# Will this change to a Trainium2 kernel pass its check?

The kernel runs 4 model parts in a row (falcon, t5enc, olmo, t5dec) on the 8 cores of one Trainium2 chip. It is written with Tile and Bass and kept as a source tree under src/, which a build step joins into one file. The check builds it, runs it in the instruction-level simulator with the race detector on, and compares the outputs with a reference. The source before the change passes.

## The change

~~~diff
--- a/src/common/psum.py
+++ b/src/common/psum.py
@@ -11,7 +11,8 @@
 def columns_of_row(nc, out, row, one, **how):
     n = row.shape[1]
     for k in range(n):
-        accumulate(nc, out[:, k : k + 1], [(row[:, k, :], one)], start=k == 0, stop=k == n - 1, **how)
+        last = accumulate(nc, out[:, k : k + 1], [(row[:, k, :], one)], start=k == 0, stop=k == n - 1, **how)
+    return last
 def transposes(nc, out, blocks, ident):
     for n, block in enumerate(blocks):
         last = nc.tensor.transpose(out[:, n, :], block, ident)
--- a/src/falcon/plan.py
+++ b/src/falcon/plan.py
@@ -12,7 +12,7 @@
     h_in=108,
     w_o=32,
     mix_in=48,
-    h2=64,
+    h2=64, ga_ba_raw=64,
     x2=80,
     mix_src=88,
     x=0, xn=8, h=16, w_qkv=124, v=148, ka=153, qa=161, pt=169, mix=181, junk=182,
--- a/src/falcon/project.py
+++ b/src/falcon/project.py
@@ -26,7 +26,7 @@
         src = cut_in(x[:], P)
         if chunks < KD:
             src = src[:, :, bass.ds((k.rank_on(nc.vector) % (KD // chunks)) * chunks, chunks)]
-        nc.vector.tensor_scalar(xn[:], src, mv[:, 0:1], rs[:], ALU.subtract, ALU.mult)
+        return nc.vector.tensor_scalar(xn[:], src, mv[:, 0:1], rs[:], ALU.subtract, ALU.mult)
     cost = 0.75 if chunks == KD else 0.07 + chunks * P / 2000.0
     return xn, k.op(f"norm{tag}", {"dve": (cost, norm)}, [ready], prio, scope=scope)
 def plan_turn(k, tag, xn, normed, dst, gains, prio, ways):
--- a/src/falcon/start.py
+++ b/src/falcon/start.py
@@ -2,11 +2,12 @@
 from concourse import bass
 from src.common.base import ACTF, ALU, F32, P, cut_in, flat
 from src.common.constants import causal
-from src.common.norms import in_runs, on_all
+from src.common.norms import on_all
+from src.common.ordering import follow
 from src.common.planner import Later, mm_us
-from src.common.psum import accumulate, affine, idle
+from src.common.psum import accumulate, affine, columns_of_row, idle
 from src.common.stream import Load
-from src.falcon.config import HC, KD, T
+from src.falcon.config import D, HC, KD, T
 def plan_start(k):
     nc, op = k.nc, k.op
     k.ident = k.const.ident
@@ -17,14 +18,24 @@
     )
     k.ready_ident = op("ident", {"pool": (0.7, k.const.make_first)}, prio=0)
     k.ready_pid_act = op("pid_act", {"act": (2.3, lambda: k.rank_on(nc.scalar))}, prio=-1)
-    op("warm_up", {"pe": (7.0, lambda: warm_up(18))}, [k.ready_ident], prio=-1)
+    op("warm_up", {"pe": (5.8, lambda: warm_up(15))}, [k.ready_ident], prio=-1)
     pid = op("pid_dve", {"dve": (2.0, lambda: k.rank_on(nc.vector))}, prio=-1)
-    raw = k.tile("ga_ba_raw", [P, 2, KD])
+    raw = k.tile("ga_ba_raw", [1, 2, D])
     ab = k.tile("ga_ba", [P, 2, KD], F32)
+    one = k.tile("one", [1, 1])
+    turned = Later(lambda: k.psum("pv", (P, 2 * KD), name="ga_ba_t"))
     def rows():
-        return [Load(raw[:, i, :], in_runs(k.ins[name][:]), [raw[:]]) for i, name in enumerate(("g_a", "b_a"))]
-    loaded = k.load("ga_ba", 0.1, rows, prio=0.12)
-    c = op("ga_ba", {"dve": (0.1, lambda: nc.vector.tensor_copy(ab[:], raw[:]))}, [loaded], 0.1)
+        nc.gpsimd.memset(one[:], 1.0)
+        return [Load(raw[:, i, :], k.ins[name][:].unsqueeze(0), [raw[:]]) for i, name in enumerate(("g_a", "b_a"))]
+    def turn():
+        out = turned.open()
+        for i in range(2):
+            row = raw[:, i, :].rearrange("o (p k) -> o k p", k=KD)
+            last = columns_of_row(nc, out[:, KD * i : KD * i + KD], row, one[:])
+        return last
+    loaded = k.load("ga_ba", 0.01, rows, prio=0.05)
+    t = op("turn_ga_ba", {"pe": (2.1, turn)}, [loaded], 0.1, opens="pv")
+    c = op("ga_ba", {"dve": (0.15, lambda: nc.vector.tensor_copy(flat(ab[:]), turned[:]))}, [t], 0.1, closes=[t])
     k.put_vectors(("g_a", "b_a"), flat(ab[:]), KD, c)
     for tag, n in (("q", 4), ("h", 8)):
         own = k.tile("ga_ba_" + tag, [P, 2, n], F32)
@@ -37,13 +48,17 @@
     nc, op = k.nc, k.op
     k.ka = k.tile("ka", [P, 2, 2, T])
     k.qa = k.tile("qa", [P, 2, 2, T])
-    def zero_ka(n):
-        return lambda: nc.gpsimd.memset(k.ka[:, n // 4, n // 2 % 2, n % 2 * T // 2 : (n % 2 + 1) * T // 2], 0.0)
+    def zero_ka(n, behind):
+        def emit():
+            inst = nc.gpsimd.memset(k.ka[:, n // 4, n // 2 % 2, n % 2 * T // 2 : (n % 2 + 1) * T // 2], 0.0)
+            for one in behind:
+                follow(k.tc, inst.ins, one.last.ins, "the port of SBUF")
+        return emit
     def zero_qa(pair):
         src = k.ident[:].unsqueeze(1).broadcast_to((P, 2 * T // P, P))
         dst = k.qa[:, pair, :, :].rearrange("p e (a b) -> p (e a) b", b=P)
         return lambda: nc.scalar.activation(dst, src, ACTF.Copy, scale=0.0)
-    piece = lambda n, deps: op(f"zero_ka{n}", {"pool": (0.46, zero_ka(n))}, [k.ready_ident, *deps], prio=0.7)
+    piece = lambda n, deps: op(f"zero_ka{n}", {"pool": (0.46, zero_ka(n, deps))}, [k.ready_ident, *deps], prio=0.7)
     k.zeroed = [piece(n, []) for n in range(4)]
     k.zeroed += [op(f"zero_qa{n}", {"act": (1.9, zero_qa(n))}, [k.ready_ident], prio=0.1) for n in range(2)]
     k.zero_rest = lambda after: k.zeroed.extend(piece(n, [after]) for n in range(4, 8))
--- a/src/falcon/tokens.py
+++ b/src/falcon/tokens.py
@@ -53,7 +53,7 @@
         return k.turned
     at = normalize(0, (("s0", "dve"), ("s1", "act")))
     pace = k.stats[0][1]
-    load_local(1, 1, 0.2, pace)
+    load_local(1, 1, 0.37, pace)
     for n in (1, 2):
         plan_loads_qkv(k, n, pace)
     k.keep_warm("warm_k", 2, [k.turned], 19.9)
@@ -61,7 +61,7 @@
     k.load_vectors(("b_k", "b_q", "b_v"), "s1", k.ready_ident, at[KD - 1], 0.5, 0.9)
     turned = normalize_share("q", 4, k.h_mid, 0.6, at[0], 11.0)
     plan_alibi(k, after=turned)
-    project(0, at, after=k.keep_warm("warm_q", 4, [turned], 0.6))
+    project(0, at)
     at = normalize(1, (("pv", "dve"), ("pv", "act")), after=turned)
     project(1, at)
     normalize_share("h", 8, k.h_in, 2.5, at[0], 15.0)
~~~

## Review

The diff places ga_ba_raw at 64 next to h2 in src/falcon/plan.py and reshapes it to one partition of 2 times D. What unit does this table use, and which tiles cover 64 onwards?

~~~text
$ cat -n src/falcon/plan.py | sed -n '1,70p'
1	from src.common.arena import places
2	from src.common.base import F32, KB, P, flat
3	from src.common.exchange import Block
4	from src.common.handover import Rows
5	from src.common.plan import TOP
6	from src.falcon.config import D, DC, KD, NS
7	HEAP = (189, 201.875)
8	SPAN = (0, TOP)
9	PLACES = places(dict(
10	    w_up0=92, w_up1=108,
11	    x_late=92,
12	    h_in=108,
13	    w_o=32,
14	    mix_in=48,
15	    h2=64,
16	    x2=80,
17	    mix_src=88,
18	    x=0, xn=8, h=16, w_qkv=124, v=148, ka=153, qa=161, pt=169, mix=181, junk=182,
19	    w_up2=0, w_up3=16, w_down1=124, w_down2=140, recv=156, part=168, rest=181,
20	))
21	BANKS = dict(acc=(0, 1), s0=(2,), s1=(3,), st=(4,), pv=(6, 7))
22	SLOTS = range(NS)
23	ATTENTION = Block(
24	    ["q", "h", *(f"{kind}{s}" for kind in ("mix", "st", "h2_") for s in SLOTS)], groups=["q", "h", "late", "h2"]
25	)
26	def down_order(s):
27	    if s < NS - 1:
28	        return [(i, 0, DC) for i in (1, 2, 3, 0)]
29	    others = lambda lo, n: [(i, lo, n) for i in (1, 2, 3)]
30	    own = [(0, lo, P) for lo in range(0, DC, P)]
31	    return [*others(0, 256), own[0], *others(256, 128), *others(384, 128), *own[1:]]
32	def down_tags(s):
33	    return "acc s0 acc s1".split() if s < NS - 1 else "acc s0 acc s1 acc s0 acc pv pv s0 acc s1 acc".split()
34	DOWN = Block(
35	    [f"part{s}_{i}_{lo}" if i else f"rows{s}.{lo}" for s in SLOTS for i, lo, _ in down_order(s)],
36	    groups=["parts", "rows"],
37	)
38	def attention_landings(k):
39	    k.h_mid = k.tile("h_mid", [P, 8, KD // 4 * P], at="h", plus=8 * KB)
40	    k.h_in = k.tile("h_in", [P, 8, KD // 2 * P])
41	    k.mix_in = k.several("mix_in", NS, [P, 8, 2, P])
42	    k.h2 = k.several("h2", NS, [P, 4, 4, P])
43	    k.st2 = k.several("st2", NS, [P, 4, 6], F32)
44	    return [t[:] for t in (k.h_mid, k.h_in, *k.mix_in, *k.h2, *k.st2)]
45	def down_landings(k):
46	    k.landed = k.several("rows", NS, [P, 8, DC], at="w_o")
47	    k.own_rows = [*k.several("own_rows", NS - 1, [P, DC], at="mix_src"), k.landed[NS - 1][:, 0, :]]
48	    k.rows = Rows([flat(t[:]) for t in k.landed[: NS - 1]], 2, D)
49	    k.recv = k.several("recv", NS, [P, 3, DC])
50	    return [t[:] for t in (*k.recv, *k.landed)]
~~~

The table gives tile names offsets that likely are kilobytes, and h2 at 64 is listed at line 42 and line 44 among attention_landings, so a remote core likely writes there. That raises a hazard: ga_ba_raw sharing bytes with a landing of an exchange. Where is attention_landings called, and in what order against plan_start?

~~~text
$ grep -rnE 'attention_landings|ATTENTION\b|def several|def places|def tile\b|zero_rest|plan_start|\.h2\b|"x2"|ga_ba_raw|"w_o"' src
src/common/arena.py:58:    def tile(self, name, shape, dtype=BF16, at=None, plus=0, bufs=1):
src/common/arena.py:64:    def several(self, name, n, shape, dtype=BF16, at=None):
src/common/arena.py:98:def places(kib):
src/t5dec/config.py:21:        "w_o": cols,
src/olmo/config.py:24:        "w_o": (None, ALL),
src/olmo/oproj.py:24:        ps = s.x2ps[i, q] = s.bank(b, [P, 4, P], F32, "x2")
src/olmo/tiles.py:110:    s.stream.load([Load(s.wo[:], s.ins["w_o"].rearrange("(h e) n -> e h n", e=E))], depth=DEPTH)
src/falcon/tokens.py:60:    k.zero_rest(k.x_done[0])
src/falcon/config.py:17:        "w_o": (None, DIE), "b_o": (DIE,),
src/falcon/start.py:10:def plan_start(k):
src/falcon/start.py:22:    raw = k.tile("ga_ba_raw", [P, 2, KD])
src/falcon/start.py:49:    k.zero_rest = lambda after: k.zeroed.extend(piece(n, [after]) for n in range(4, 8))
src/falcon/mlp.py:35:            return lambda: [(w(d), k.h2[s][:, d // 4, d % 4, :]) for d in range(KD)]
src/falcon/plan.py:23:ATTENTION = Block(
src/falcon/plan.py:38:def attention_landings(k):
src/falcon/plan.py:42:    k.h2 = k.several("h2", NS, [P, 4, 4, P])
src/falcon/plan.py:44:    return [t[:] for t in (k.h_mid, k.h_in, *k.mix_in, *k.h2, *k.st2)]
src/falcon/plan.py:46:    k.landed = k.several("rows", NS, [P, 8, DC], at="w_o")
src/falcon/oproj_ln2.py:12:    k.w_o = k.several("w_o", 8, [P, 2, DC])
src/falcon/oproj_ln2.py:19:            return [Load(k.w_o[i][:], k.ins["w_o"][bass.ds(row, FC), :].rearrange("(f p) n -> p f n", p=P))]
src/falcon/oproj_ln2.py:27:        x2 = k.tile(f"x2_{s}", [P, DC], F32, at="x2", plus=s * 2 * KB)
src/falcon/oproj_ln2.py:64:            affine(nc, "act", k.h2[s][:, 0, i, :], tp[:, i, :], k.column("g_m", i), k.column("b_m", i))
src/falcon/oproj_ln2.py:68:    send = lambda: share_in_die(k.ex, f"h2_{s}", k.h2[s], ALL_ENGINES, "h2")
src/falcon/kernel.py:9:from src.falcon.plan import ATTENTION, BANKS, DOWN, HEAP, PLACES, SPAN, attention_landings, down_landings
src/falcon/kernel.py:10:from src.falcon.start import plan_start, plan_zero_scores
src/falcon/kernel.py:21:    k.ex.open(ATTENTION, attention_landings(k))
src/falcon/kernel.py:22:    plan_start(k)
src/t5enc/config.py:23:        "w_o": (None, ALL),
src/t5enc/plan.py:75:ATTENTION = """
src/t5enc/tiles.py:39:    e.w_o = t("w_o", [P, KT_D, DC])
src/t5enc/tiles.py:83:    w_o = e.ins["w_o"][:, :].rearrange("(r p j) n -> p r j n", p=P, j=2)
src/t5enc/kernel.py:11:    ATTENTION, FEED_FORWARD, FREE_BANK, HAND_OVER, HAND_OVER_BANKS, O_BANK, PT_BANKS, SCORE_BANKS, SETS, START,
src/t5enc/kernel.py:43:    run_script(ATTENTION, attention_steps(e))
~~~

The grep showed src/falcon/kernel.py:21 opening ATTENTION with attention_landings(k) ahead of plan_start at line 22, where start.py:22 makes ga_ba_raw; src/common/arena.py:58, 64 and 98 define tile, several and places. What does kernel.py set up around lines 21 and 22, and which other planning steps follow?

~~~text
$ cat -n src/falcon/kernel.py | sed -n '1,60p'
1	from src.common.arena import in_bytes
2	from src.common.base import P
3	from src.common.planner import PlannedLayer
4	from src.common.sections import Relay
5	from src.falcon.attention import plan_attention, plan_exchange_mix
6	from src.falcon.config import NB, NS
7	from src.falcon.mlp import plan_down, plan_load_w_down, plan_load_w_up, plan_up
8	from src.falcon.oproj_ln2 import plan_ln2, plan_loads_o, plan_o_proj
9	from src.falcon.plan import ATTENTION, BANKS, DOWN, HEAP, PLACES, SPAN, attention_landings, down_landings
10	from src.falcon.start import plan_start, plan_zero_scores
11	from src.falcon.tokens import plan_ln1_qkv
12	def make(program):
13	    k = PlannedLayer(program, "falcon", 0, PLACES, BANKS)
14	    k.space.take(*in_bytes(SPAN))
15	    k.space.heap(*in_bytes(HEAP))
16	    k.space.take_banks()
17	    return k
18	def attend_and_up(k):
19	    k.w_up, k.ready_up, k.w_down, k.ready_down = {}, {}, {}, {}
20	    k.hid, k.hid_ready, k.up_read = {}, {}, {}
21	    k.ex.open(ATTENTION, attention_landings(k))
22	    plan_start(k)
23	    plan_zero_scores(k)
24	    plan_ln1_qkv(k)
25	    plan_loads_o(k)
26	    k.junk = [(t, None) for t in k.several("junk", 2, [P, 512])]
27	    mix_src = k.several("mix_src", NS, [P, 2, 2, P])
28	    mixed = [plan_attention(k, j, mix_src[j // 2]) for j in range(NB)]
29	    sent = [plan_exchange_mix(k, s, mix_src[s], mixed[2 * s : 2 * s + 2]) for s in range(NS)]
30	    stats = [plan_o_proj(k, s, sent[s]) for s in range(NS)]
31	    k.h2_in = [plan_ln2(k, s, stats[s]) for s in range(NS)]
32	    qkv = lambda b: [k.k_done[b], k.q_done[b], k.v_done[b], k.v_done[b + 1]]
33	    plan_load_w_up(k, 0, k.x_read, 1.3, pace=k.k_done[4])
34	    plan_load_w_up(k, 2, [*k.x2_ready, k.x_done[1]], 1.4, pace=k.k_done[4])
35	    plan_load_w_up(k, 3, qkv(0) + qkv(2), 1.5, pace=k.k_done[4])
36	    plan_load_w_up(k, 1, qkv(4) + qkv(6), 1.6)
37	    for s in range(NS):
38	        after = [k.last_exp]
39	        if s:
40	            after.append(k.settle(f"settle_h2_{s - 1}", "h2", k.h2_in[s - 1], 8.0, 8.5))
41	        plan_up(k, s, [k.h2_in[s], k.o_done[2]], after)
42	    plan_load_w_down(k, 1, qkv(6), 1.7, pace=k.hid_ready[1][1])
43	    plan_load_w_down(k, 2, mixed, 1.8)
44	    plan_load_w_down(k, 3, k.up_read[3][0:1], 1.9)
45	    plan_load_w_down(k, 0, k.up_read[3][1:2], 2.0)
46	    k.plan.run()
47	    k.ex.close()
48	def down(k, early):
49	    k.ex.open(DOWN, down_landings(k))
50	    k.relay = Relay(k.tc, "down", ("summed", "copied"))
51	    for s in range(NS):
52	        plan_down(k, s)
53	    k.early(early, 70)
54	    k.plan.run()
55	    k.ex.close()
~~~

How does a tile made after h2 at the same offset get ordered or refused against h2 in the arena?

~~~text
$ cat -n src/common/arena.py | sed -n '1,80p'
1	from src.common.base import BF16, F32, KB, row_bytes
2	from src.common.plan import SBUF_KB
3	BANK, BANKS = 2 * KB, 8
4	class Ledger:
5	    def __init__(self, what, size):
6	        self.what, self.size, self.spans = what, size, []
7	    def take(self, who, lo, hi):
8	        assert 0 <= lo < hi <= self.size, f"{who} takes {self.what} {lo}..{hi} of {self.size}"
9	        for a, b, other in self.spans:
10	            assert b <= lo or hi <= a, f"{who} takes {self.what} {lo}..{hi}, of which {other} holds {a}..{b}"
11	        self.spans.append((lo, hi, who))
12	    def drop(self, who, lo, hi):
13	        self.check(who, lo, hi)
14	        kept = []
15	        for a, b, other in self.spans:
16	            if b <= lo or hi <= a:
17	                kept.append((a, b, other))
18	                continue
19	            kept += [(x, y, other) for x, y in ((a, lo), (hi, b)) if x < y]
20	        self.spans = kept
21	    def check(self, who, lo, hi, name="a span"):
22	        at = lo
23	        for a, b, other in sorted(self.spans):
24	            if other == who and a <= at < b:
25	                at = b
26	        assert at >= hi, f"{who} asks for {name} on {self.what} {lo}..{hi} and does not hold {at}..{hi}"
27	class Arena:
28	    def __init__(self, sbuf, psum):
29	        self.sbuf, self.psum = sbuf, psum
30	        self.bytes, self.banks = Ledger("bytes", int(SBUF_KB * KB)), Ledger("banks", BANKS)
31	    def space(self, who, places=()):
32	        return Space(self, who, dict(places))
33	class Space:
34	    def __init__(self, arena, who, places):
35	        self.arena, self.who, self.places = arena, who, places
36	        self.heaps, self.found = [], {}
37	    def take(self, *spans):
38	        for lo, hi in spans:
39	            self.arena.bytes.take(self.who, lo, hi)
40	    def drop(self, *spans):
41	        for lo, hi in spans:
42	            self.arena.bytes.drop(self.who, lo, hi)
43	    def heap(self, *spans):
44	        self.heaps = [list(span) for span in spans]
45	    def more_heap(self, *spans):
46	        self.heaps += [list(span) for span in spans]
47	    def end_heap(self, lo, hi):
48	        self.heaps = [h for h in self.heaps if h[1] <= lo or h[0] >= hi]
49	    def _find(self, name, size):
50	        if name not in self.found:
51	            heap = next((h for h in self.heaps if h[1] - h[0] >= size), None)
52	            assert heap, f"{self.who}: no heap has {size} bytes for {name}, only {self.heaps}"
53	            self.found[name] = (heap[0], size)
54	            heap[0] += size
55	        at, room = self.found[name]
56	        assert size <= room, f"{self.who}: {name} grows from {room} to {size} bytes"
57	        return at
58	    def tile(self, name, shape, dtype=BF16, at=None, plus=0, bufs=1):
59	        size = -(-row_bytes(shape, dtype) // 32) * 32
60	        key = name if at is None else at
61	        offset = self.places[key] + plus if key in self.places else self._find(key, size * bufs)
62	        self.arena.bytes.check(self.who, offset, offset + size * bufs, name)
63	        return self.arena.sbuf.tile(list(shape), dtype, name=name, offset=offset, bufs=bufs)
64	    def several(self, name, n, shape, dtype=BF16, at=None):
65	        key, step = name if at is None else at, row_bytes(shape, dtype)
66	        if key not in self.places:
67	            return [self.tile(f"{name}{i}", shape, dtype) for i in range(n)]
68	        return [self.tile(f"{name}{i}", shape, dtype, key, i * step) for i in range(n)]
69	    def take_banks(self, lo=0, hi=BANKS):
70	        self.arena.banks.take(self.who, lo, hi)
71	    def drop_banks(self, lo=0, hi=BANKS):
72	        self.arena.banks.drop(self.who, lo, hi)
73	    def bank(self, index, shape, dtype=F32, name="bank"):
74	        size = row_bytes(shape, dtype)
75	        self.arena.banks.check(self.who, index, index + -(-size // BANK), name)
76	        return self.arena.psum.tile(list(shape), dtype, name=name, offset=BANK * index)
77	class Turns:
78	    def __init__(self, items):
79	        self.items, self.taken = list(items), 0
80	    def next(self):
~~~

The arena shows that Space.tile at lines 58-63 checks ownership of a span and forwards a fixed offset to arena.sbuf.tile, with no test of two live tiles; kernel.py:21-22 makes h2 before ga_ba_raw. Which lines of the library say how a pool treats a tile whose fixed offset overlaps an older tile?

~~~text
$ grep -rnE 'offset=|overlap|released tile|already released|use.after|stale|superseded|older tile|evict' lib/concourse/tile.py
(library or docs, not printed)
~~~

The previous result in arena.py did not show how ATTENTION is opened; kernel.py:21 calls k.ex.open. Where do open and landings stand in src/common, and where are follow and columns_of_row defined?

~~~text
$ grep -rnE 'def (open|close|follow|columns_of_row|accumulate|put_vectors|load|share_in_die|settle|affine|in_runs)\b|landings|clear_landing|def .*(ready|permit|free)' src/common
src/common/stream.py:18:    def load(self, loads, *, after=None, queue=None, depth=RING, name="stream"):
src/common/routes.py:35:def share_in_die(ex, name, tile_, engines, group):
src/common/psum.py:2:def accumulate(nc, out, pairs, start=True, stop=True, each=None, **how):
src/common/psum.py:11:def columns_of_row(nc, out, row, one, **how):
src/common/psum.py:32:def affine(nc, engine, out, in_, scale=None, bias=None):
src/common/exchange.py:33:    def open(self, block, landings):
src/common/exchange.py:35:        self._open, landings = ExitStack(), list(landings)
src/common/exchange.py:37:            self.tc.collective(replica_groups=WHOLE_CHIP, sems=block.slots, shared_outs=landings)
src/common/exchange.py:44:    def close(self):
src/common/exchange.py:101:    def settle(self, name):
src/common/norms.py:27:def in_runs(vector):
src/common/planner.py:92:    def open(self):
src/common/planner.py:107:    def load(self, name, mbytes, loads, deps=(), prio=0, pace=None, queue="sp", plain=False):
src/common/planner.py:117:    def settle(self, name, group, sent, us, prio):
src/common/planner.py:126:    def put_vectors(self, names, tile, width, ready):
src/common/ordering.py:3:def follow(tc, inst, earlier, reason):
~~~

In lib/concourse/tile.py the grep pointed to lines 78, 596, 2147 and 2149, which did not yet settle overlap. src/common/exchange.py:37 hands the landings, h2 among them, to tc.collective as shared_outs. What does Exchange.open do with them, and when is the collective entered?

~~~text
$ cat -n src/common/exchange.py | sed -n '25,104p'
25	    def __init__(self, slot):
26	        self.slot, self.due, self.sources = slot, dict.fromkeys(range(CORES), 0), {r: [] for r in range(CORES)}
27	    def note(self, rank, source, count):
28	        self.due[rank] += count
29	        self.sources[rank].append(source)
30	class Exchange:
31	    def __init__(self, tc):
32	        self.tc, self.nc, self.cc, self._open = tc, tc.nc, None, None
33	    def open(self, block, landings):
34	        assert self._open is None, "the block before is still open"
35	        self._open, landings = ExitStack(), list(landings)
36	        self.cc = self._open.enter_context(
37	            self.tc.collective(replica_groups=WHOLE_CHIP, sems=block.slots, shared_outs=landings)
38	        )
39	        free, self._sets = iter(self.cc.sems), {}
40	        for name in block.sets:
41	            shared = name in block.like
42	            self._sets[name] = Set(self._sets[block.like[name]].slot if shared else next(free))
43	        self._groups = {name: Group(next(free)) for name in block.groups}
44	    def close(self):
45	        for name in self._groups:
46	            self.settle(name)
47	        owing = [name for name, one in self._sets.items() if any(one.owed.values())]
48	        assert not owing, f"nobody awaits {owing}"
49	        self._open.close()
50	        self._open = None
51	    def broadcast(self, name, dst, src, *, group=None, **pattern):
52	        one, group = self._sets[name], group and self._groups[group]
53	        one.expect(self.cc.remote_dma_broadcast_einops(
54	            dst, src, remote_sem=one.slot, local_sem=group.slot if group else None, **pattern
55	        ), dst)
56	        one.triggers.append(self.cc.last_trigger.ins)
57	        note_own_send(self.tc, self.cc.last_trigger.ins)
58	        if group:
59	            for rank in range(CORES):
60	                group.note(rank, src, self.nc.gpsimd.remote_dma_broadcast_local_sem_inc)
61	    def arrive(self, name, into=None, hold=False):
62	        one = self._sets[name]
63	        owed, landed = set(one.owed.values()), one.into[0]
64	        assert len(owed) == 1, f"{name} brings the cores different counts: {one.owed}"
65	        one.forget()
66	        return self.cc.wait_inc(one.slot, *owed, acquire=landed if into is None else into, block_collective=hold)
67	    def arrive_on(self, rank, *names):
68	        for one in (self._sets[name] for name in names):
69	            self.cc.wait_inc(one.slot, one.owed[rank], acquire=one.into[rank])
70	    def forget(self, *names):
71	        for name in names:
72	            self._sets[name].forget()
73	    def gather(self, name, dst, src, **how):
74	        self.broadcast(name, dst, src, **how)
75	        return self.arrive(name)
76	    def skip_own(self, name, inst):
77	        skip_triggers(self.tc, inst.ins, self._sets[name].triggers)
78	    def send(self, name, moves, *, group=None, then=None, apart=False):
79	        group, plans = group and self._groups[group], {rank: moves(rank) for rank in range(CORES)}
80	        set_of = lambda rank: self._sets[name(rank) if callable(name) else name]
81	        for rank, plan in plans.items():
82	            lanes = [engine for engines, _, _ in plan for engine in engines]
83	            assert len(set(lanes)) == len(lanes), (rank, lanes)
84	            for engines, src, to in plan:
85	                for dst_rank, landing in to:
86	                    set_of(rank).expect(len(engines), landing, [dst_rank])
87	                if group:
88	                    group.note(rank, src, len(engines))
89	        for arm, rank in arms(self.tc, [ENG.Pool]):
90	            sem, fused = set_of(rank).slot.sem, []
91	            for engines, src, to in plans[rank]:
92	                found = [(landing, *address(arm, dst_rank, engines)) for dst_rank, landing in to]
93	                into = [bass.Dst(landing, rid=rid, pnc=pnc, write_sem=sem) for landing, rid, pnc, _ in found]
94	                fused.append(bass.RemoteDMATransfer(dma_engine_mask=found[0][3], srcs=[src], dsts=into))
95	            if fused:
96	                sent = self.cc.remote_dma_fused(fused, local_sem=group.slot if group else None)
97	                if apart:
98	                    skip_own_sends(self.tc, sent.ins, "it shares no bytes with the broadcasts before it")
99	            if then:
100	                then(rank)
101	    def settle(self, name):
102	        group = self._groups[name]
103	        due, group.due = group.due, dict.fromkeys(range(CORES), 0)
104	        if not any(due.values()):
~~~

exchange.py:36-38 enters the collective inside open itself, so h2 is declared a remote landing before start.py's Load writes ga_ba_raw on the same bytes; hazard one is remote h2 data or its readiness against ga_ba_raw. What do the library pages say shared_outs waits for, and how a local access to those bytes inside the collective is treated?

~~~text
$ grep -rnE shared_outs lib/concourse
(library or docs, not printed)
~~~

The grep pointed to lib/concourse/tile.py lines 2329-2342, 2429-2445 and 2528 for how a collective treats shared_outs. What barrier and what tile ownership does entry impose on a landing such as h2, and what becomes of a local tile over it between entry and exit?

~~~text
$ cat -n lib/concourse/tile.py | sed -n '2334,2412p'
(library or docs, not printed)
~~~

Tile's text showed that, for groups other than HBM pairs, the first step of the entry barrier carries the shared APs; it did not yet show how a later local tile over h2 is treated. Hazard one stays open. Which tiles in src/falcon are made while planning and which inside an emitted step, and does any other tile made after a landing lie on that landing's bytes?

~~~text
$ grep -rnE 'k\.tile\(|k\.several\(|Later\(|k\.psum\(|from_pool|\.release\(|affine\(|add_dep|plan_exchange_mix|def rows' src/falcon
src/falcon/tokens.py:13:        x[b] = k.tile(f"x{b}", [P, D], at="x", plus=b * 4 * KB)
src/falcon/tokens.py:21:        x[tag] = k.tile(f"x{tag}", [P, D], at="x_late", plus=plus)
src/falcon/tokens.py:31:    h0 = k.tile("h0", [P, 2, KD, P], at="h")
src/falcon/tokens.py:46:        own = k.tile("own_" + tag, [P, n, P], at="x_late", plus={"q": 8, "h": 10}[tag] * KB)
src/falcon/start.py:14:        idle(nc, k.psum("st", (P, 4, P), name="warm_up")[:], k.ident, count)
src/falcon/start.py:22:    raw = k.tile("ga_ba_raw", [P, 2, KD])
src/falcon/start.py:23:    ab = k.tile("ga_ba", [P, 2, KD], F32)
src/falcon/start.py:24:    def rows():
src/falcon/start.py:30:        own = k.tile("ga_ba_" + tag, [P, 2, n], F32)
src/falcon/start.py:38:    k.ka = k.tile("ka", [P, 2, 2, T])
src/falcon/start.py:39:    k.qa = k.tile("qa", [P, 2, 2, T])
src/falcon/start.py:52:    k.mask_t = k.tile("mask_t", [P, P])
src/falcon/start.py:53:    k.mask_q = k.tile("mask_q", [P, 512])
src/falcon/start.py:54:    slope = k.tile("slope", [P, HC])
src/falcon/start.py:55:    k.m_cols = k.several("m_cols", 2, [P, 2, P])
src/falcon/start.py:76:    consts = Later(lambda: k.psum("acc", (P, 2), F32, name="aux_c"))
src/falcon/start.py:81:    col = k.tile("aux_c_sb", [P, 2], F32)
src/falcon/start.py:85:        return lambda: affine(nc, "dve", row, row, bias=col[r, pair : pair + 1])
src/falcon/start.py:92:    cc = op("aux_c", {"dve": (0.1, lambda: affine(nc, "dve", col[:], consts[:]))}, [tu], prio=3, closes=[tu])
src/falcon/mlp.py:11:    w = k.w_up[q] = k.several(f"w_up{q}", 4, [P, 4, 512])
src/falcon/mlp.py:18:    w = k.w_down[i] = k.several(f"w_down{i}", 4, [P, 4, DC], at=("w_up1", "w_down1", "w_down2", "w_up0")[i])
src/falcon/mlp.py:27:        hid = k.tile("hid0", [P, KF, P])
src/falcon/mlp.py:29:        hid = k.tile(f"hid{s}", [P, KF, P], at="h2", plus=(s - 1) * 4 * KB)
src/falcon/mlp.py:32:        acc = Later(lambda: k.psum("acc", (P, 4, P), name="up"))
src/falcon/mlp.py:49:    rest = k.tile(f"rest{s}", [P, DC], F32, at="rest", plus=s * 2 * KB)
src/falcon/mlp.py:55:        acc = Later(lambda tag_of=tag_of: k.psum(tag_of, (P, DC), name="down"))
src/falcon/mlp.py:75:    part = k.tile(f"part{s}_{i}_{lo}", [P, width], at="part", plus=((3 * s + i - 1) * DC + lo) * 2)
src/falcon/mlp.py:81:            k.relay.did("copied", affine(nc, "act", part[:], acc[:, :width]))
src/falcon/project.py:9:    nc, out, ve = k.nc, k.tile(name, [P, 1], F32, bufs=3), k.tile(name + "_ve", [P, 1], F32, bufs=3)
src/falcon/project.py:10:    a = k.op(name + "_ve", {"dve": (0.1, lambda: affine(nc, "dve", ve[:], mv[:, 1:2], bias=EPS))}, [after], prio)
src/falcon/project.py:15:    st = k.tile("ln1_st", [P, 4, 6], F32, bufs=2)
src/falcon/project.py:16:    mv = k.tile("ln1_mv", [P, 2], F32, bufs=2)
src/falcon/project.py:18:    xn = k.tile(f"xn_{tag}", [P, P, chunks], at=key, plus=plus)
src/falcon/project.py:37:        tile = Later(lambda bank=bank: k.psum(bank, (P, per, P), BF16, name="ln1_t"))
src/falcon/project.py:42:                affine(nc, engine, dst(d), tile[:, d - lo, :], k.column(gains[0], d), k.column(gains[1], d))
src/falcon/project.py:59:            w = k.tile(f"{name}_sb{part}", [P, size, FC], at="w_qkv", plus=(8 * n + 4 * part) * KB)
src/falcon/project.py:69:    k.v = k.tile("v", [P, NB, HC, DH + 1])
src/falcon/project.py:75:    acc = Later(lambda: k.psum("acc", (P, 2, 256), name="kq"))
src/falcon/project.py:89:                last = affine(nc, engine, dst[r, f, e, cols], acc[r, f, :size], bias=k.column(bias, f)[r])
src/falcon/project.py:105:    acc = Later(lambda: k.psum(bank, (P, FC), name="v_acc"))
(73 lines in all)
~~~

In the 40 lines shown, mlp.py:29 puts hid tiles at h2 while planning and start.py:22 makes the raw tile while planning; no line showed an older tile used after a younger one. Hazard one is now whether h2, made first, may be used after ga_ba_raw on the same bytes. Which page or library line states that rule?

~~~text
$ grep -rnE '(tile|pool|slot|alloc).*(overlap|same bytes|same address|reus(e|es|ed|ing)|stale|newer|younger|supersed|fixed offset|explicit offset|offset=)' docs
(library or docs, not printed)
~~~

The grep pointed to docs/trainium-docs/programming-models/02-tile.md lines 48-62: tiles with offsets may share bytes, and a first write gets waits on tiles written earlier. Hazard one turns on h2 carried by the collective's entry before ga_ba_raw is written. What does that section say about a tile used again after a later tile took its bytes?

~~~text
$ cat -n docs/trainium-docs/programming-models/02-tile.md | sed -n '26,66p'
(library or docs, not printed)
~~~

The page showed at line 48 that the first write of a tile placed by an offset waits for the last use of tiles written earlier on its bytes, and at line 62 that one instruction whose source tile and target tile share bytes ends the compile in a deadlock. With exchange.py:36-38 carrying h2 at entry, hazard one likely fires. The pv bank, the memset of one, the follow calls and dropped warm_q stay open. Does the check report a cycle of waits?

## Verdict

1. The change places ga_ba_raw at 64 in src/falcon/plan.py, the offset of h2. Before, ga_ba_raw had no entry in PLACES, so arena.py:49-57 took it from the heap of plan.py:7, away from h2. 2. plan.py:42 and 44 make h2 a landing. kernel.py:21 opens ATTENTION before plan_start at line 22; exchange.py:36-38 enters tc.collective at once with h2 in shared_outs. The library text says that, except on HBM pairs, the first barrier step carries the shared APs, so Tile likely counts h2 as written there. 3. arena.py:62-63 checks ownership of the span and passes the offset on; it does not refuse two live tiles. Ordering falls to Tile: the page on offsets says that a first write waits for the last use of tiles written earlier on those bytes. 4. The load of ga_ba_raw comes after the entry and then likely waits for the last use of h2. mlp.py:35 reads h2 in the up projection. 5. That read likely depends on the first normalization, whose gains come through turn_ga_ba and ga_ba from ga_ba_raw. The load would wait for its own consequence: a cycle. 6. hid at mlp.py:29 also shares h2's bytes, but goes the other way, likely written after h2 is read. 7. Still open, weighed lower: the opening of bank pv by turn_ga_ba, the memset of one beside the load, follow in zero_ka, the third argument of load_local, raised from 0.2 to 0.37, and the removed warm_q. Result: deadlock, likely found by the build.

Forecast: deadlock.

## The check

~~~text
tile_stack_falcon_t5_olmo_t5dec.py: 49 modules, 3458 lines
E   concourse.bass_interp.DeadlockException: Deadlock detected!
E   Tile ga_ba_raw_124 (needed by I-25815, InstRemoteWaitInc from src/common/stream.py:27) is waiting for a slot of tag 'offset=65536 bytes=8192 bufs=1 align_bytes=32' of pool 'arena' (bufs=1); live tiles on the bytes of that tag's free slots: h20_113, h21_114.
E   If tiles on the same bytes must be live at the same time, give one of them other bytes, for example with offset= or a larger ring window.
Core 0 deadlocked waiting for tile slot ga_ba_raw_124 (space=SB, bytes=1048576, tag=Some("offset=65536 bytes=8192 bufs=1 align_bytes=32_arena_95")) in I-25815
(cores stuck: [0]; every core's waits and its program are in check.log)
1 failed
~~~

## Finding the cause

The message names ga_ba_raw waiting at offset 65536 for 8192 bytes while tiles h20 and h21 are live there. The table puts x2 at 80 and mix_src at 88, a gap of 8 KB. When is x2 written and last read, and is any of it loaded early?

~~~text
$ cat -n src/falcon/oproj_ln2.py | sed -n '1,75p'
1	from concourse import bass
2	from src.common.base import ALU, BF16, F32, KB, P
3	from src.common.norms import on_all
4	from src.common.planner import Later, mm_us
5	from src.common.psum import affine, transposes
6	from src.common.routes import ALL_ENGINES, NEAR_ENGINES, share_in_die
7	from src.common.stream import Load
8	from src.falcon.config import DC, FC, NS
9	from src.falcon.project import plan_rstd
10	def plan_loads_o(k):
11	    nc, k.x2, k.x2_ready, k.o_done = k.nc, [], [], {}
12	    k.w_o = k.several("w_o", 8, [P, 2, DC])
13	    place = lambda: (k.rank_on(nc.sync) // 4, k.rank_on(nc.sync) % 4)
14	    def load_w_o(i):
15	        def loads():
16	            g, _ = place()
17	            gi = g * -1 + 1 if i & 4 else g
18	            row = (gi * 4 + k.in_die(nc.sync, i & 3)) * FC
19	            return [Load(k.w_o[i][:], k.ins["w_o"][bass.ds(row, FC), :].rearrange("(f p) n -> p f n", p=P))]
20	        return loads
21	    k.ready_w_o = [k.load(f"w_o{i}", 0.25, load_w_o(i), prio=1.2, pace=k.k_done[4]) for i in range(8)]
22	    b_o, k.b_down = k.tile("b_o", [P, DC], at="x", plus=4 * KB), k.tile("b_down", [P, DC])
23	    biases = lambda: [Load(t[:], on_all(k.ins[n][:], DC)) for t, n in ((b_o, "b_o"), (k.b_down, "b_down"))]
24	    bias = k.load("biases", 0.25, biases, [k.x_done[1]], prio=1.1)
25	    for s in range(NS):
26	        xs = k.tile(f"xs{s}", [P, DC], at="x", plus=s * KB)
27	        x2 = k.tile(f"x2_{s}", [P, DC], F32, at="x2", plus=s * 2 * KB)
28	        def load(s=s, xs=xs):
29	            g, c = place()
30	            return [Load(xs[:], k.ins["x"][bass.ds((g + 2 * s) * P, P), bass.ds(c * DC, DC)])]
31	        def add(xs=xs, x2=x2):
32	            nc.vector.tensor_tensor(x2[:], xs[:], b_o[:], ALU.add)
33	        ld = k.load(f"xs{s}", 0.13, load, [k.x_done[0]], prio=1.1)
34	        k.x2.append(x2)
35	        k.x2_ready.append(k.op(f"x2_{s}", {"dve": (0.6, add)}, [ld, bias, k.k_done[2]], 9))
36	def plan_o_proj(k, s, arrived):
37	    nc, tag = k.nc, f"o{s}"
38	    where = "acc" if s < NS - 1 else "s0"
39	    acc = Later(lambda: k.psum(where, (P, DC), name="o"))
40	    pairs = lambda i: lambda: [(k.mix_in[s][:, i, f, :], k.w_o[i][:, f, :]) for f in range(2)]
41	    prio = 27 if s == 0 else 30 + s
42	    pieces = [(lambda t: t[:], pairs(i), [arrived, k.ready_w_o[i]], i == 0, i == 7, prio) for i in range(8)]
43	    first, k.o_done[s] = k.sum_in_pieces(tag, acc, where, tag, pieces, mm_us(DC, 2))
44	    add = lambda: nc.vector.tensor_tensor(k.x2[s][:], acc[:], k.x2[s][:], ALU.add)
45	    stats = lambda: nc.vector.bn_stats(k.st2[s][:, 0, :], k.x2[s][:])
46	    a = k.op(f"{tag}.add", {"dve": (0.7, add)}, [k.o_done[s], k.x2_ready[s]], 8, closes=[first], scope=tag)
47	    b = k.op(f"{tag}.stats", {"dve": (0.6, stats)}, [a], 8, scope=tag)
48	    send = lambda: share_in_die(k.ex, f"st{s}", k.st2[s], NEAR_ENGINES, "late")
49	    return k.send(f"send_st{s}", send, [b], 7, (8.0, 12.0, 13.0, 11.0)[s])
50	def plan_ln2(k, s, arrived):
51	    nc, tag = k.nc, f"ln2_{s}"
52	    op = lambda name, ways, deps, **kw: k.op(f"{tag}.{name}", ways, deps, 7, scope=tag, **kw)
53	    mv = k.tile("ln2_mv", [P, 2], F32, bufs=2)
54	    ag = op("aggr", {"dve": (0.27, lambda: nc.vector.bn_aggr(mv[:], k.st2[s][:]))}, [arrived])
55	    rs, ready = plan_rstd(k, f"{tag}.rs", mv, ag, 7)
56	    xn = k.tile("ln2_xn", [P, DC], bufs=2)
57	    def norm():
58	        nc.vector.tensor_scalar(xn[:], k.x2[s][:], mv[:, 0:1], rs[:], ALU.subtract, ALU.mult)
59	    tp = Later(lambda: k.psum("s1", (P, 4, P), BF16, name="ln2_t"))
60	    def turn():
61	        transposes(nc, tp.open(), [xn[:, i * P : (i + 1) * P] for i in range(4)], k.ident[:])
62	    def out():
63	        for i in range(4):
64	            affine(nc, "act", k.h2[s][:, 0, i, :], tp[:, i, :], k.column("g_m", i), k.column("b_m", i))
65	    n = op("norm", {"dve": (0.4, norm)}, [ready])
66	    t = op("turn", {"pe": (mm_us(P, 4), turn)}, [n], opens="s1")
67	    e = op("out", {"act": (1.5, out)}, [t, k.ready_vec["g_m"]], closes=[t])
68	    send = lambda: share_in_die(k.ex, f"h2_{s}", k.h2[s], ALL_ENGINES, "h2")
69	    return k.send(f"send_h2_{s}", send, [e], 7, (7.0, 9.0, 9.0, 9.0)[s])
~~~

The table in src/falcon/plan.py names x2 at 80, while the places of other tiles could reach 80 to 88 through at= and plus=. Which tiles of src/falcon are placed by at= or several, so that each that can lie on 80 to 88 is known?

~~~text
$ grep -rnE 'at="|at=|k\.several\(|plus=|space\.(take|drop|heap|more_heap)' src/falcon
src/falcon/tokens.py:13:        x[b] = k.tile(f"x{b}", [P, D], at="x", plus=b * 4 * KB)
src/falcon/tokens.py:21:        x[tag] = k.tile(f"x{tag}", [P, D], at="x_late", plus=plus)
src/falcon/tokens.py:31:    h0 = k.tile("h0", [P, 2, KD, P], at="h")
src/falcon/tokens.py:46:        own = k.tile("own_" + tag, [P, n, P], at="x_late", plus={"q": 8, "h": 10}[tag] * KB)
src/falcon/start.py:70:    k.m_cols = k.several("m_cols", 2, [P, 2, P])
src/falcon/mlp.py:11:    w = k.w_up[q] = k.several(f"w_up{q}", 4, [P, 4, 512])
src/falcon/mlp.py:18:    w = k.w_down[i] = k.several(f"w_down{i}", 4, [P, 4, DC], at=("w_up1", "w_down1", "w_down2", "w_up0")[i])
src/falcon/mlp.py:29:        hid = k.tile(f"hid{s}", [P, KF, P], at="h2", plus=(s - 1) * 4 * KB)
src/falcon/mlp.py:49:    rest = k.tile(f"rest{s}", [P, DC], F32, at="rest", plus=s * 2 * KB)
src/falcon/mlp.py:75:    part = k.tile(f"part{s}_{i}_{lo}", [P, width], at="part", plus=((3 * s + i - 1) * DC + lo) * 2)
src/falcon/project.py:18:    xn = k.tile(f"xn_{tag}", [P, P, chunks], at=key, plus=plus)
src/falcon/project.py:59:            w = k.tile(f"{name}_sb{part}", [P, size, FC], at="w_qkv", plus=(8 * n + 4 * part) * KB)
src/falcon/plan.py:39:    k.h_mid = k.tile("h_mid", [P, 8, KD // 4 * P], at="h", plus=8 * KB)
src/falcon/plan.py:41:    k.mix_in = k.several("mix_in", NS, [P, 8, 2, P])
src/falcon/plan.py:42:    k.h2 = k.several("h2", NS, [P, 4, 4, P])
src/falcon/plan.py:43:    k.st2 = k.several("st2", NS, [P, 4, 6], F32)
src/falcon/plan.py:46:    k.landed = k.several("rows", NS, [P, 8, DC], at="w_o")
src/falcon/plan.py:47:    k.own_rows = [*k.several("own_rows", NS - 1, [P, DC], at="mix_src"), k.landed[NS - 1][:, 0, :]]
src/falcon/plan.py:49:    k.recv = k.several("recv", NS, [P, 3, DC])
src/falcon/oproj_ln2.py:12:    k.w_o = k.several("w_o", 8, [P, 2, DC])
src/falcon/oproj_ln2.py:22:    b_o, k.b_down = k.tile("b_o", [P, DC], at="x", plus=4 * KB), k.tile("b_down", [P, DC])
src/falcon/oproj_ln2.py:26:        xs = k.tile(f"xs{s}", [P, DC], at="x", plus=s * KB)
src/falcon/oproj_ln2.py:27:        x2 = k.tile(f"x2_{s}", [P, DC], F32, at="x2", plus=s * 2 * KB)
src/falcon/kernel.py:14:    k.space.take(*in_bytes(SPAN))
src/falcon/kernel.py:15:    k.space.heap(*in_bytes(HEAP))
src/falcon/kernel.py:16:    k.space.take_banks()
src/falcon/kernel.py:26:    k.junk = [(t, None) for t in k.several("junk", 2, [P, 512])]
src/falcon/kernel.py:27:    mix_src = k.several("mix_src", NS, [P, 2, 2, P])
~~~

The two results showed x2 at 80 plus s times 2 KB, written by DVE behind a load, bias and k_done[2], and the xn of project.py:18 has its place given by the variables key and plus, while mlp.py:18 picks by i among w_up1, w_down1, w_down2 and w_up0. Which key and plus does project.py use there, and can that tile reach 80 to 88?

~~~text
$ cat -n src/falcon/project.py | sed -n '8,56p'
8	def plan_rstd(k, name, mv, after, prio):
9	    nc, out, ve = k.nc, k.tile(name, [P, 1], F32, bufs=3), k.tile(name + "_ve", [P, 1], F32, bufs=3)
10	    a = k.op(name + "_ve", {"dve": (0.1, lambda: affine(nc, "dve", ve[:], mv[:, 1:2], bias=EPS))}, [after], prio)
11	    power = lambda: rsqrt_on_pool(nc, out[:], ve[:], k.const.minus_half[:, 0:1])
12	    return out, k.op(name, {"pool": (0.6, power)}, [a, k.ready_ident], prio)
13	def plan_ln1_block(k, tag, x, loaded, prio, chunks=KD, after=None):
14	    nc, scope = k.nc, f"ln1_{tag}"
15	    st = k.tile("ln1_st", [P, 4, 6], F32, bufs=2)
16	    mv = k.tile("ln1_mv", [P, 2], F32, bufs=2)
17	    key, plus = {0: ("xn", 0), 1: ("xn", 4 * KB), "q": ("x_late", 12 * KB), "h": ("x_late", 14 * KB)}[tag]
18	    xn = k.tile(f"xn_{tag}", [P, P, chunks], at=key, plus=plus)
19	    def stats(i):
20	        return lambda: nc.vector.bn_stats(st[:, i, :], x[:, i * 512 : (i + 1) * 512])
21	    done = [k.op(f"stats{tag}.{i}", {"dve": (0.6, stats(i))}, [loaded[i], after], prio, scope=scope) for i in range(4)]
22	    k.stats[tag] = done
23	    ag = k.op(f"aggr{tag}", {"dve": (0.27, lambda: nc.vector.bn_aggr(mv[:], st[:]))}, done, prio, scope=scope)
24	    rs, ready = plan_rstd(k, f"rs{tag}", mv, ag, prio)
25	    def norm():
26	        src = cut_in(x[:], P)
27	        if chunks < KD:
28	            src = src[:, :, bass.ds((k.rank_on(nc.vector) % (KD // chunks)) * chunks, chunks)]
29	        return nc.vector.tensor_scalar(xn[:], src, mv[:, 0:1], rs[:], ALU.subtract, ALU.mult)
30	    cost = 0.75 if chunks == KD else 0.07 + chunks * P / 2000.0
31	    return xn, k.op(f"norm{tag}", {"dve": (cost, norm)}, [ready], prio, scope=scope)
32	def plan_turn(k, tag, xn, normed, dst, gains, prio, ways):
33	    nc, out, chunks, scope = k.nc, {}, xn.shape[-1], f"ln1_{tag}"
34	    per = min(8, chunks)
35	    for n, (bank, engine) in enumerate(ways):
36	        lo = n * per
37	        tile = Later(lambda bank=bank: k.psum(bank, (P, per, P), BF16, name="ln1_t"))
38	        def pe(lo=lo, tile=tile):
39	            transposes(nc, tile.open(), [xn[:, :, lo + i] for i in range(per)], k.ident[:])
40	        def empty(first, lo=lo, tile=tile, engine=engine):
41	            for d in range(first, first + per // 2):
42	                affine(nc, engine, dst(d), tile[:, d - lo, :], k.column(gains[0], d), k.column(gains[1], d))
43	        cost = {"pe": (mm_us(P, per), pe)}
44	        t = k.op(f"turn{tag}.{lo}", cost, [normed, k.ready_ident], prio, opens=bank, scope=scope)
45	        k.turned, prev, us = t, None, {"act": act_us(P, True), "dve": 0.27}[engine]
46	        for first in (lo, lo + per // 2):
47	            prev = k.op(
48	                f"evac{tag}.{first}", {engine: (per // 2 * us, lambda empty=empty, first=first: empty(first))},
49	                [t, k.ready_vec[gains[0]], prev], prio, closes=[t] if first > lo else (), scope=scope,
50	            )
51	            for d in range(first, first + per // 2):
52	                out[d] = prev
53	    return out
54	def plan_loads_qkv(k, n, pace=None):
55	    nc = k.nc
56	    for name, prio, parts in ((("w_k", 0.15, 2), ("w_q", 0.35, 1), ("w_v", 0.4, 1))[n],):
~~~

The look at project.py covers the normalized tiles; the callers that pass the tag, from which project.py:17 picks the place, and the order of normalization lie in src/falcon/tokens.py. Which tags do lines 8 to 68 pass, and what do k_done[2] and x_done stand behind?

~~~text
$ cat -n src/falcon/tokens.py | sed -n '8,68p'
8	def plan_ln1_qkv(k):
9	    nc = k.nc
10	    k.k_done, k.q_done, k.v_done, k.x_done = {}, {}, {}, {}
11	    x, loaded = {}, {}
12	    def load_local(b, parts, prio, pace=None):
13	        x[b] = k.tile(f"x{b}", [P, D], at="x", plus=b * 4 * KB)
14	        ops = []
15	        for i in range(parts):
16	            def part(c=slice(i * D // parts, (i + 1) * D // parts)):
17	                return [Load(x[b][:, c], k.ins["x"][b * P : (b + 1) * P, c], [x[b][:]])]
18	            ops.append(k.load(f"x{b}.{i}", 0.5 / parts, part, prio=prio, pace=pace, plain=parts > 1))
19	        loaded[b] = [ops[i * parts // 4] for i in range(4)]
20	    def load_shared(tag, plus, first, per, engine):
21	        x[tag] = k.tile(f"x{tag}", [P, D], at="x_late", plus=plus)
22	        row = lambda: (k.rank_on(engine) // per + first) * P
23	        return lambda: [Load(x[tag][:], k.ins["x"][bass.ds(row(), P), :])]
24	    load_local(0, 2, 0.1)
25	    k.w_qkv, k.ready_w, k.stats = {}, {}, {}
26	    plan_loads_qkv(k, 0)
27	    plan_v_tile(k)
28	    xq = load_shared("q", 0, 2, 4, nc.scalar)
29	    loaded["q"] = [k.load("xq", 0.5, xq, [k.ready_pid_act], -0.5, queue="act")] * 4
30	    loaded["h"] = [k.load("xh", 0.5, load_shared("h", 4 * KB, 4, 2, nc.sync), prio=0.5)] * 4
31	    h0 = k.tile("h0", [P, 2, KD, P], at="h")
32	    share, k.x_read = {}, []
33	    def normalize(b, ways, after=None):
34	        xn, normed = plan_ln1_block(k, b, x[b], loaded[b], b, after=after)
35	        k.x_done[b] = normed
36	        return plan_turn(k, b, xn, normed, lambda d: h0[:, b, d, :], ("g_a", "b_a"), b + 0.5, ways)
37	    def project(b, at, after=None):
38	        cols, src = slice(b * P, (b + 1) * P), lambda d: h0[:, b, d, :]
39	        k.k_done[b] = plan_kq(k, b, "w_k", src, cols, at, 20 + b)
40	        k.q_done[b] = plan_kq(k, b, "w_q", src, cols, at, 20 + b, after)
41	        if b == 0:
42	            after = k.keep_warm("warm_v", 4, [k.last_pe], 20.4)
43	        k.v_done[b] = plan_v(k, b, src, at, 20.5 + b, after, bank=f"s{b}")
44	    def normalize_share(tag, n, into, prio, after, lag):
45	        xn, normed = plan_ln1_block(k, tag, x[tag], loaded[tag], prio, chunks=n, after=after)
46	        own = k.tile("own_" + tag, [P, n, P], at="x_late", plus={"q": 8, "h": 10}[tag] * KB)
47	        gains = ("g_a" + tag, "b_a" + tag)
48	        at = plan_turn(k, tag, xn, normed, lambda d: own[:, d, :], gains, prio, (("s0", "act"),))
49	        def send():
50	            k.ex.gather(tag, into[:], flat(own[:]), group=tag, **BY_RANK)
51	        share[tag] = k.send(f"send_{tag}", send, list(set(at.values())), prio, lag)
52	        k.x_read.append(k.settle(f"settle_{tag}", tag, share[tag], 22.0, 8.5))
53	        return k.turned
54	    at = normalize(0, (("s0", "dve"), ("s1", "act")))
55	    pace = k.stats[0][1]
56	    load_local(1, 1, 0.37, pace)
57	    for n in (1, 2):
58	        plan_loads_qkv(k, n, pace)
59	    k.keep_warm("warm_k", 2, [k.turned], 19.9)
60	    k.zero_rest(k.x_done[0])
61	    k.load_vectors(("b_k", "b_q", "b_v"), "s1", k.ready_ident, at[KD - 1], 0.5, 0.9)
62	    turned = normalize_share("q", 4, k.h_mid, 0.6, at[0], 11.0)
63	    plan_alibi(k, after=turned)
64	    project(0, at)
65	    at = normalize(1, (("pv", "dve"), ("pv", "act")), after=turned)
66	    project(1, at)
67	    normalize_share("h", 8, k.h_in, 2.5, at[0], 15.0)
68	    for n in (1, 2, 3):
~~~

The lines of tokens.py and project.py showed xn at the xn place or at x_late plus 12 or 14 KB, and x_late starts at 92, so no xn reaches 80 to 88. k_done[2], which the first write of x2 awaits, follows the normalization. Does the kernel pass with the raw row at 80, on the bytes of x2, instead of 64?

The message names ga_ba_raw waiting for offset 65536 with 8192 bytes while h20 and h21 are live there. src/falcon/plan.py:42 and 44 list h2 among the landings, and kernel.py:21 enters the collective with them before plan_start at line 22. Entry makes h2 live ahead of the load of ga_ba_raw. Its last use is likely in the up projection of mlp.py:35, which likely depends on the first normalization, whose gains in ga_ba are made from that load. So the load likely waits on a release that its own result must bring about. The setting line is ga_ba_raw=64 in the hunk of plan.py. The bytes of x2 at 80 to 88 are no landing, and oproj_ln2.py:32 and 35 first write x2 on DVE behind k_done[2].

~~~diff
--- a/src/falcon/plan.py
+++ b/src/falcon/plan.py
@@ -12,8 +12,8 @@
     h_in=108,
     w_o=32,
     mix_in=48,
-    h2=64, ga_ba_raw=64,
-    x2=80,
+    h2=64,
+    x2=80, ga_ba_raw=80,
     mix_src=88,
     x=0, xn=8, h=16, w_qkv=124, v=148, ka=153, qa=161, pt=169, mix=181, junk=182,
     w_up2=0, w_up3=16, w_down1=124, w_down2=140, recv=156, part=168, rest=181,
~~~

The build should place the raw row at 81920, below mix_src at 88 KB, and the slot cycle should be gone. The first write of x2 waits for turn_ga_ba, the last use of ga_ba_raw, which likely ends long before. The check likely passes.

~~~text
tile_stack_falcon_t5_olmo_t5dec.py: 49 modules, 3458 lines
Relative error of output 0 in the simulator: 4.741e-03
Relative error of output 1 in the simulator: 6.382e-03
Relative error of output 2 in the simulator: 7.222e-03
Relative error of output 3 in the simulator: 8.189e-03
1 passed
~~~

## Why

The change sets ga_ba_raw=64 in src/falcon/plan.py, the offset of h2. kernel.py:21 opens ATTENTION with h2 among its landings before line 22 plans the load of ga_ba_raw. By 02-tile.md, line 48, the first write of a tile with offset= waits for the last use of tiles written earlier on its bytes. Tile's scheduler stopped the build: ga_ba_raw waited for 8192 bytes at 65536, where h20 and h21 were live. mlp.py:35 reads h2; that this read depends on the gains made from ga_ba_raw is likely, and no run isolates it. With only ga_ba_raw moved to 80, the offset of x2, the check passed, which bears out the placement. Here ga_ba_raw failed on the bytes of h2, a landing opened before its load, and held on the heap before the change and on the bytes of x2, no landing, after the patch.

Read before the verdict: src/falcon/plan.py:1-70, src/falcon/kernel.py:1-60, src/common/arena.py:1-80, src/common/exchange.py:25-104, lib/concourse/tile.py:2334-2412, docs/trainium-docs/programming-models/02-tile.md:26-66.
